# Will this change to a Trainium2 kernel pass its check?

The kernel runs 3 model parts in a row (eva02, sana, gemma270) on the 8 cores of one Trainium2 chip. It is written with Tile and Bass and kept as a source tree under src/, which a build step joins into one file. The check builds it, runs it in the instruction-level simulator with the race detector on, and compares the outputs with a reference. The source before the change passes.

## The change

~~~diff
--- a/src/eva02/attend.py
+++ b/src/eva02/attend.py
@@ -60,6 +60,9 @@
 def run(m, L):
     peaks.whole(m, L, 0, (0, 2))
     peaks.half(m, L, 1, 0, (4, 5))
+    for tile in (2, 3):
+        qkv.project_v(m, L, tile)
+    qkv.keep_v(m, L, 0, m.act)
     qkv.project(m, L, "q", 4, 5, 6, 7)
     qkv.correct(m, L, "q", 1)
     rope.products_beside(m, L, "q", 1, 0)
@@ -70,9 +73,10 @@
         qkv.project_v(m, L, tile)
     peaks.join(m, L, 1)
     peaks.half(m, L, 2, 0, (5, 4))
+    scores(m, L, 1)
     for tile in (6, 7):
         qkv.project_v(m, L, tile)
-    qkv.keep_v(m, L, 1, m.act)
+    qkv.keep_v(m, L, 1, m.dve)
     L.early_free = [L.v_done]
     m.stream.done("e_qkv", L.v_done)
     L.mixT_at = []
@@ -83,7 +87,7 @@
                 peaks.join(m, L, tile + 1)
             if tile + 2 < TILES:
                 peaks.half(m, L, tile + 2, 0)
-        scores(m, L, s + 1)
+            scores(m, L, s + 1)
         if tile == 1:
             rope.combine(m, L, "q", 1, peaks.next_bank(L), m.act)
         values(m, L, s)
--- a/src/eva02/layer.py
+++ b/src/eva02/layer.py
@@ -36,28 +36,27 @@
     qkv.project(m, L, "k", 3)
     norm_in.token_parts(m, L, 0)
     rope.over_std(m, L, 0, dve)
-    norm_in.stats(m, L, 5, 6)
+    norm_in.stats(m, L, 5, 6, 7)
     norm_in.turn_token_parts(m, L, 0, 6, act)
     norm_in.turn(m, L, 5, act)
     rope.tables(m, L, 0, (6, 7), (act, act))
-    cols.turn(7)
     qkv.project(m, L, "k", 4)
     norm_in.turn(m, L, 6, act)
+    qkv.project(m, L, "k", 5)
+    norm_in.turn(m, L, 7, act)
+    norm_in.join(m, L, 1)
+    norm_in.scale(m, L, "v", pool, strided)
     norm_in.weight_sums(m, L, "qk", strided, 7)
     qkv.project(m, L, "q", 0, 1)
+    cols.turn(6)
     norm_in.weight_parts(m, L, "qk", cols, 7)
-    norm_in.stats(m, L, 7)
-    qkv.project(m, L, "k", 5)
-    norm_in.turn(m, L, 7, act)
+    qkv.project(m, L, "k", 6)
     norm_in.turn_weight_parts(m, L, "qk", 7, act)
-    norm_in.join(m, L, 1)
-    norm_in.scale(m, L, "v", pool, strided)
+    norm_in.token_parts(m, L, 1)
+    rope.over_std(m, L, 1, dve)
     qkv.project(m, L, "q", 2, 3)
-    qkv.project(m, L, "k", 6)
     for n in "kq":
         qkv.correct(m, L, n, 0)
-    norm_in.token_parts(m, L, 1)
-    rope.over_std(m, L, 1, dve)
     qkv.project(m, L, "k", 7)
     norm_in.turn_token_parts(m, L, 1, 6, act)
     norm_in.weight_sums(m, L, "v", strided, 7)
@@ -68,15 +67,12 @@
     norm_in.turn_weight_parts(m, L, "v", 1, act)
     rope.products(m, L, "q", 0, 1)
     rope.combine(m, L, "k", 0, 3, act)
+    rope.products(m, L, "k", 1, 2)
     for tile in (0, 1):
         qkv.project_v(m, L, tile)
-    rope.products(m, L, "k", 1, 2)
     rope.combine(m, L, "q", 0, 5, act)
-    for tile in (2, 3):
-        qkv.project_v(m, L, tile)
     rope.combine(m, L, "k", 1, 4, act)
     m.preload("Exp")
-    qkv.keep_v(m, L, 0, act)
 def rest(m, L, cols, rows, with_half, meanwhile):
     clear_old(m, L)
     marks = project.project(m, L, rows)
--- a/src/schedule.py
+++ b/src/schedule.py
@@ -51,19 +51,18 @@
         hello = m.exchange.hello(E.arm_at["k", 1])
         attend.run(m, E)
         m.preload("Silu")
-        m.stream.issue(upto="e_o2")
-        tokens.load_own(m, E)
-        rows.load(m.sp, ROWS)
-        scols.load(m.sp)
-        gcols.load(m.sp)
+        small = [lambda: rows.load(m.sp, ROWS), lambda: scols.load(m.sp), lambda: gcols.load(m.sp), lambda: tokens.load_own(m, E)]
+        for load, upto in zip(small, ("e_gate0", "e_up0", "e_gate1", "e_up1")):
+            m.stream.issue(upto=upto)
+            load()
         m.stream.issue(upto=m.stream.loads[14].name)
         m.sp.wait(hello)
+        load_cache(m, G, "k", E.early_free)
         project.trade(m, E)
         scols.turn(3)
         gcols.turn(4)
         turn_keys = lambda groups, banks, lane=m.act: [cache.turn_keys(m, G, n, bank, lane) for n, bank in zip(groups, banks)]
-        beside_norm = lambda i: i and turn_keys((0, 1, 2, 3), (2, 3, 7, 2))
-        load_cache(m, G, "k", [E.recv_at, *E.early_free])
+        beside_norm = lambda i: turn_keys(*(((0, 1, 2), (4, 5, 6)), ((3, 4, 5), (2, 3, 7)))[i])
         eva02.rest(m, E, cols, rows, lambda half, mark: norm_in.moments(m, S, half, mark), beside_norm)
         load_cache(m, G, "v", [E.recv_at, E.own_free])
         m.stream.issue(upto="s_up0")
@@ -72,9 +71,9 @@
         there = []
         def beside_norm():
             there.append(m.exchange.to_first("y0", y0_all, E.y, E.y_at))
-            turn_keys((4, 5, 6), (6, 0, 1))
+            turn_keys((6, 7), (6, 0))
         def beside_state():
-            turn_keys((7, 8, 9), (4, 5, 6), m.dve)
+            turn_keys((8, 9), (4, 5), m.dve)
             gemma_tables.build(m, G, gcols)
         sana.to_norm(m, S, scols, rows, beside_norm, beside_state)
         m.stream.issue()
~~~

## Review

The diff moves the load_cache call for k ahead of project.trade and drops E.recv_at from its waits, and it interleaves the small loads with the stream. This look at src/schedule.py, named in the diff, asks what load_cache writes, on which queue, and what the waits in its argument order.

~~~text
$ cat -n src/schedule.py | sed -n '1,80p'
1	from concourse import mybir
2	from src.common import consts, order
3	from src.common.arena import Shelf
4	from src.common.exchange import Exchange
5	from src.common.machine import Machine
6	from src.common.stream import Stream
7	from src.eva02 import attend, layer as eva02, project, tokens
8	from src.eva02.plan import Plan as EvaPlan, loads as eva_loads
9	from src.gemma270 import cache, layer as gemma, tables as gemma_tables
10	from src.gemma270.plan import Plan as GemmaPlan, cols as gemma_cols, load_cache, loads as gemma_loads
11	from src.sana import layer as sana, norm_in
12	from src.sana.plan import Plan as SanaPlan, loads as sana_loads
13	EVA_COLS = [("eva02_g_m", 8), ("eva02_b_m", 8), ("eva02_g_hid", 11), ("eva02_b_hid", 11), ("eva02_b_q", 1), ("eva02_b_k", 1), ("eva02_b_v", 1)]
14	SANA_COLS = [("sana_g_a", 9), ("sana_b_a", 9), ("sana_g_m", 9), ("sana_b_m", 9), ("sana_b_q", 9), ("sana_b_mup", 12)]
15	ROWS = [("eva02_b_gate", 0, 0), ("sana_b_o", 0, 1344), ("eva02_b_up", 32, 0), ("sana_b_mdown", 32, 1344)]
16	ROWS += [("sana_b_k", 64, 0), ("sana_b_v", 64, 1152), ("eva02_b_o", 96, 0), ("eva02_b_down", 96, 1024)]
17	def store(nc, pid, out, sent, own, a=0, b=128):
18	    if a == 0:
19	        nc.sync.dma_start(out=order.blocks(out[:, :])[0], in_=own)
20	    target = out[:, :].rearrange("(p s) d -> p s d", s=8)
21	    source = sent.rearrange("(s p) d -> p s d", s=8)
22	    nc.sync.dma_start(out=target[a:b, 1:8], in_=source[a:b, 1:8], cond=pid == 0)
23	def program(tc, ins, outs):
24	    nc = tc.nc
25	    y0_all = nc.dram_tensor("y0_all", [1024, 1024], outs[0].dtype)[:, :]
26	    y1_all = nc.dram_tensor("y1_all", [1024, 1152], outs[0].dtype)[:, :]
27	    m = Machine(tc, ins)
28	    m.stream, m.exchange = Stream(m), Exchange(m)
29	    m.stream.plan(eva_loads(ins) + sana_loads(ins) + gemma_loads(ins))
30	    E = EvaPlan(m)
31	    S = SanaPlan(m, E.y)
32	    G = GemmaPlan(m, S.y)
33	    shelf = Shelf(m.sbuf, "c", "const")
34	    consts.place(m, shelf)
35	    cols = consts.Columns(m, shelf, "e", EVA_COLS)
36	    scols = consts.Columns(m, shelf, "s", SANA_COLS)
37	    gcols = consts.Columns(m, shelf, "g", gemma_cols())
38	    rows = consts.Rows(m, shelf, 2496)
39	    strided = consts.Strided(m, shelf, "eva02_g_a", "eva02_b_a")
40	    with m.section("eva02"):
41	        consts.load(m, m.act)
42	        tokens.load_all(m, E, lambda: strided.load(m.sp))
43	        consts.build(m)
44	        for x in (cols, scols, gcols):
45	            x.clear()
46	        cols.load(m.sp)
47	        eva02.begin(m, E)
48	        eva02.fill(m, E)
49	        rows.clear()
50	        eva02.projections(m, E, cols, strided)
51	        hello = m.exchange.hello(E.arm_at["k", 1])
52	        attend.run(m, E)
53	        m.preload("Silu")
54	        m.stream.issue(upto="e_o2")
55	        tokens.load_own(m, E)
56	        rows.load(m.sp, ROWS)
57	        scols.load(m.sp)
58	        gcols.load(m.sp)
59	        m.stream.issue(upto=m.stream.loads[14].name)
60	        m.sp.wait(hello)
61	        project.trade(m, E)
62	        scols.turn(3)
63	        gcols.turn(4)
64	        turn_keys = lambda groups, banks, lane=m.act: [cache.turn_keys(m, G, n, bank, lane) for n, bank in zip(groups, banks)]
65	        beside_norm = lambda i: i and turn_keys((0, 1, 2, 3), (2, 3, 7, 2))
66	        load_cache(m, G, "k", [E.recv_at, *E.early_free])
67	        eva02.rest(m, E, cols, rows, lambda half, mark: norm_in.moments(m, S, half, mark), beside_norm)
68	        load_cache(m, G, "v", [E.recv_at, E.own_free])
69	        m.stream.issue(upto="s_up0")
70	    with m.section("sana"):
71	        m.preload("Gelu_apprx_tanh")
72	        there = []
73	        def beside_norm():
74	            there.append(m.exchange.to_first("y0", y0_all, E.y, E.y_at))
75	            turn_keys((4, 5, 6), (6, 0, 1))
76	        def beside_state():
77	            turn_keys((7, 8, 9), (4, 5, 6), m.dve)
78	            gemma_tables.build(m, G, gcols)
79	        sana.to_norm(m, S, scols, rows, beside_norm, beside_state)
80	        m.stream.issue()
~~~

The printed lines show that load_cache comes from src/gemma270/plan.py (line 10) and is called with E.recv_at and E.early_free at line 66; they do not show what it writes or its queue. This look at the Gemma plan asks where the k cache is placed, and how the waits argument is used.

~~~text
$ cat -n src/gemma270/plan.py | sed -n '1,80p'
1	import concourse.bass as bass
2	from src.common.arena import BF16, FP32, Shelf
3	from src.common.machine import Batch
4	from src.common.stream import Load, ktiles
5	from src.gemma270 import config as C
6	class Plan:
7	    def __init__(self, m, y1):
8	        self.y1 = y1
9	        s = m.sbuf
10	        self.k = s.place("g_k", [128, C.SEQS, C.TILES, 2, 128], BF16, "early", 0)
11	        self.v = s.place("g_v", [128, C.SEQS, C.TILES, 2, 128], BF16, "early", 17408)
12	        w = Shelf(s, "g", "work", 33792)
13	        self.one_plus = w.put("one_plus", [128, 20], FP32)
14	        self.gain = w.put("gain", [128, 5, 2], FP32)
15	        self.rot = w.put("rot", [128, 2, 5, 2], FP32)
16	        self.xT = w.put("xT", [128, C.KT, 2], FP32)
17	        self.sq = w.put("sq", [128, 80], FP32)
18	        self.rstd = w.put("rstd", [128, 5], FP32)
19	        self.diag = w.put("diag", [128, 6, 16], FP32)
20	        self.tmp = w.put("tmp", [128, 80], FP32)
21	        self.h = w.put("h", [128, C.KT, 2], BF16)
22	        self.xsq = w.put("xsq", [128, C.KT, 10], FP32)
23	        self.qkv = w.put("qkv", [128, 12, 2], FP32)
24	        self.a = w.put("a", [128, 5, 2, 2], FP32)
25	        self.b = w.put("b", [128, 5, 2, 2], FP32)
26	        self.q16 = w.put("q16", [128, 2, 2, 4], BF16)
27	        self.k16 = w.put("k16", [128, 2, 2], BF16)
28	        self.s = w.put("s", [128, 2, C.TILES + 1, 4], FP32)
29	        self.p = w.put("p", [128, 2, C.TILES + 1, 4], BF16)
30	        self.peak = w.put("peak", [128, 8], BF16)
31	        self.diag16 = w.put("diag16", [128, 8], BF16)
32	        self.top = w.put("top", [128, 8], FP32)
33	        self.sums = w.put("sums", [128, 8], FP32)
34	        self.fresh = w.put("fresh", [128, 2, 2, 4], FP32)
35	        self.mix = w.put("mix", [128, 8, 2], BF16)
36	        self.y = w.put("y", [128, C.KT, 2], FP32)
37	        self.xm = w.put("xm", [128, C.KT, 2], FP32)
38	        self.h2 = w.put("h2", [128, C.KT, C.TOKENS], BF16)
39	        self.gelu = w.put("gelu", [128, 2, C.TOKENS], FP32)
40	        self.hid = w.put("hid", [128, 2, C.TOKENS], BF16)
41	        self.part = w.put("part", [128, C.KT, C.TOKENS], FP32)
42	        self.fin = w.put("fin", [128, C.KT, C.TOKENS], FP32)
43	        self.xs = w.put("xs", [128, C.KT, C.TOKENS], FP32)
44	        self.xrow = w.put("xrow", [128, C.D], FP32)
45	        self.rows = w.put("rows", [128, C.D], BF16)
46	        self.all = m.exchange.box("g_all", [128, 8, C.KT, 2], FP32)
47	        self.parts = m.exchange.box("g_parts", [128, 8, C.KT * C.TOKENS], FP32)
48	def cols():
49	    n = lambda x: "gemma270_" + x
50	    return [(n("g_a"), 5), (n("g_a2"), 5), (n("g_m"), 5), (n("g_m2"), 5), (n("g_qn"), 2), (n("g_kn"), 2), (n("cos"), 1), (n("sin"), 1)]
51	def loads(ins):
52	    w = {k: ins["gemma270_w_" + k] for k in ("q", "k", "v", "o", "gate", "up", "down")}
53	    return [
54	        Load("g_q0", [(0, [128, 5, 640], ktiles(w["q"], 0, 640))]),
55	        Load("g_q1k", [(0, [128, 5, 384], ktiles(w["q"], 640, 1024)), (1920, [128, 5, 256], ktiles(w["k"], 0, 256))]),
56	        Load("g_vg", [(0, [128, 5, 256], ktiles(w["v"], 0, 256)), (1280, [128, 5, 256], ktiles(w["gate"], 0, 256))]),
57	        Load("g_o0", [(0, [128, 5, 640], ktiles(w["o"], 0, 640, (0, 640)))]),
58	        Load("g_o1d", [(0, [128, 3, 640], ktiles(w["o"], 0, 640, (640, 1024))), (1920, [128, 2, 640], ktiles(w["down"], 0, 640))]),
59	        Load("g_up", [(0, [128, 5, 256], ktiles(w["up"], 0, 256))]),
60	    ]
61	def load_cache(m, L, which, after):
62	    m.sp.wait(*after)
63	    L.kv_at = getattr(L, "kv_at", {})
64	    for n, dst in ((which, getattr(L, which)),):
65	        for b in range(C.SEQS):
66	            batch = Batch(m.tc, f"cache_{n}{b}")
67	            src = m.ins[f"gemma270_{n}_past"][bass.ds(m.pid + 8 * b, 1), 0, :, :].squeeze(0)
68	            batch.add(m.sp, dst[:, b, :, :, :].rearrange("p t f e -> p t (f e)"), src.rearrange("(t p) e -> p t e", p=128))
69	            L.kv_at[n, b] = batch.all
~~~

load_cache waits on its marks on m.sp and then writes g_k, placed at early offset 0, with g_v at 17408 (src/gemma270/plan.py lines 10, 11, 61-69). The E in the call is EvaPlan from src/eva02/plan.py by line 8 of src/schedule.py. This look asks which EVA tiles share region early.

~~~text
$ cat -n src/eva02/plan.py | sed -n '1,80p'
1	from src.common.arena import BF16, FP32, Shelf
2	from src.eva02 import config as C
3	from src.common.stream import Load, ktiles
4	class Plan:
5	    def __init__(self, m):
6	        s, place = m.sbuf, m.sbuf.place
7	        self.x = place("e_x", [128, 8, C.D], BF16, "early", 0)
8	        self.xT = place("e_xT", [128, C.KT, C.TOKENS], BF16, "early", 16384)
9	        w = Shelf(s, "e", "work")
10	        self.trigT = w.put("trigT", [128, 2, C.TOKENS], BF16)
11	        self.t = w.put("t", [128, 3, 2, 512], BF16)
12	        wg = w.put("wg", [128, 3, C.KT, 128], BF16)
13	        self.wg = {n: wg[:, i, :, :] for i, n in enumerate("qkv")}
14	        self.ax = w.put("ax", [128, C.TOKENS], BF16)
15	        self.aw = w.put("aw", [128, 3, 128], BF16)
16	        self.cw = w.put("cw", [128, 3, 128], BF16)
17	        self.bias = w.put("bias", [128, 3], FP32)
18	        self.arm = {"q": w.put("qa", [128, C.TOKENS], BF16), "k": w.put("ka", [128, C.TOKENS], BF16)}
19	        self.peaks = w.put("peaks", [128, C.TOKENS], BF16)
20	        self.spread = w.put("spread", [128, 8, 128], BF16)
21	        self.minus = w.put("minus", [128, 128], BF16)
22	        self.va = w.put("va", [128, 8, 2, 66], BF16)
23	        self.p = w.put("p", [128, 3, C.TOKENS], BF16)
24	        self.wide = self.p[:, 0, :].rearrange("p (t i d) -> p t i d", t=8, i=2)
25	        self.cx = self.p[:, 2, :].rearrange("p (t n) -> p t n", t=8)
26	        self.peak = w.put("peak", [128, 8, 2, 2], FP32)
27	        self.over = w.put("over", [128, 8, 2], FP32)
28	        self.mix = w.put("mix", [128, 8, 128], BF16)
29	        self.trig = w.put("trig", [128, 2, 8, 32], BF16)
30	        self.xstats = w.put("xstats", [128, 8, 2, 6], FP32)
31	        self.mv = w.put("mv", [128, 8, 2], FP32)
32	        self.rstd = w.put("rstd", [128, 8], FP32)
33	        self.std = w.put("std", [128, 8], FP32)
34	        assert w.at <= 40576, w.at
35	        self.mixT = place("e_mixT", [128, C.TOKENS], BF16, "work", 40576)
36	        self.own = place("e_own", [128, C.D], BF16, "early", 32768)
37	        self.recv = m.exchange.box("e_recv", [128, 8, 128], BF16)
38	        f = Shelf(s, "f", "work")
39	        self.x1 = f.put("x1", [128, C.D], FP32)
40	        self.z = f.put("z", [128, C.D], BF16)
41	        self.zT = [f.put("zT", [128, C.KT, 128], BF16), m.exchange.box("f_zT_peer", [128, C.KT, 128], BF16)]
42	        self.silu = f.put("silu", [128, 2, C.CHUNK], FP32)
43	        self.hid = f.put("hid", [128, 2, C.HID], FP32)
44	        self.zh = f.put("zh", [128, 2, C.HID], BF16)
45	        self.y = f.put("y", [128, C.D], BF16)
46	        self.zhT = f.put("zhT", [128, 2, C.HID_KT, 128], BF16)
47	        self.part = f.put("part", [128, C.D], BF16)
48	        self.stats = [f.put(f"stats{g}", [128, C.HID_CHUNKS, 6], FP32) for g in range(2)]
49	        self.half = f.put("half", [128, 2, 2], FP32)
50	        self.both = f.put("both", [128, 2, 4], FP32)
51	        self.theirs = f.put("theirs", [128, 2, 2], FP32)
52	        self.hrstd = f.put("hrstd", [128, 2], FP32)
53	        self.half_peer = [m.exchange.box(f"f_half_peer{g}", [128, 2], FP32) for g in range(2)]
54	        self.part_peer = m.exchange.box("f_part_peer", [128, C.D], BF16)
55	        self.ffn_shelf = f
56	def loads(ins):
57	    w = {k: ins["eva02_w_" + k] for k in ("q", "k", "v", "o", "gate", "up", "down")}
58	    out = [Load("e_qkv", [])]
59	    for i, (a, b) in enumerate(((0, 3), (3, 6), (6, 8))):
60	        out.append(Load(f"e_o{i}", [(0, [128, b - a, C.D], ktiles(w["o"][a * 128 : b * 128, :], 0, C.D))]))
61	    for c in range(C.HID_CHUNKS):
62	        for n in ("gate", "up"):
63	            out.append(Load(f"e_{n}{c}", [(0, [128, C.KT, C.CHUNK], ktiles(w[n], c * C.CHUNK, (c + 1) * C.CHUNK))]))
64	    for i in range(3):
65	        out.append(Load(f"e_down{i}", [(0, [128, 3, C.D], ktiles(w["down"][i * 384 : (i + 1) * 384, :], 0, C.D))]))
66	    tail = [(0, [128, 1, C.D], ktiles(w["down"][1152:1280, :], 0, C.D)), (C.D, [128, 1, C.D], ktiles(w["down"][C.HID - 128 :, :], 0, C.D))]
67	    out.append(Load("e_down3", tail))
68	    return out
~~~

The diff changes src/eva02/attend.py at three hunks; among the changes, keep_v for half 0 moves into run, scores for step 1 moves earlier, and the scores call in the loop becomes conditional. This look at that file asks what run orders and what early_free holds.

~~~text
$ cat -n src/eva02/attend.py | sed -n '1,80p'
1	from concourse import mybir
2	from src.eva02 import peaks, qkv, rope
3	OP = mybir.AluOpType
4	ACT = mybir.ActivationFunctionType
5	SUMS = 7
6	TILES = 8
7	def scores(m, L, step):
8	    tile, part = divmod(step, 2)
9	    pair = 2 * ((step + 1) % 2)
10	    at = slice(tile * 128, (tile + 1) * 128)
11	    for h in range(2):
12	        m.bank_wait(pair + h)
13	    for j in range(4):
14	        key = (4 * part + j) * 128
15	        for h in range(2):
16	            out = m.psum.bank(pair + h)[:, j * 128 : (j + 1) * 128]
17	            q, k = (L.arm[n][peaks.rows(h), :] for n in "qk")
18	            m.nc.tensor.matmul(out, k[:, key : key + 128], q[:, at], start=j == 0, stop=False, skip_group_check=True)
19	    m.pe.wait(L.row_at[tile])
20	    for h in range(2):
21	        row = L.peaks[peaks.rows(h), at].unsqueeze(1).to_broadcast([64, 4, 128])
22	        inst = m.nc.tensor.matmul(m.psum.bank(pair + h), L.minus[peaks.rows(h), :], row, start=False, stop=True, skip_group_check=True)
23	    m.act.wait(m.pe.mark(inst), L.p_free[step % 3])
24	    src = m.psum.banks(pair, 2).rearrange("p a b -> p (a b)")
25	    mark = m.act.mark(m.nc.scalar.activation(L.p[:, step % 3, :], src, ACT.Exp, bias=m.const["zero"][:, 0:1], scale=0.125))
26	    m.bank_free(mark, pair, pair + 1)
27	    L.p_at[step % 3] = mark
28	def values(m, L, step):
29	    tile, part = divmod(step, 2)
30	    m.pe.wait(L.p_at[step % 3], L.va_at, L.row_at.get(tile + 1) if part else None)
31	    if part == 0:
32	        m.bank_wait(SUMS)
33	    for j in range(4):
34	        for h in range(2):
35	            out = m.psum.bank(SUMS)[:, h * 65 : h * 65 + 65]
36	            at = h * 512 + j * 128
37	            inst = m.nc.tensor.matmul(
38	                out, L.p[:, step % 3, at : at + 128], L.va[:, 4 * part + j, h, 0:65], start=part + j + h == 0, stop=part == 1 and j == 3, skip_group_check=True
39	            )
40	    L.p_free[step % 3] = m.pe.mark(inst)
41	def divide(m, L, tile):
42	    v, dve = m.nc.vector, m.dve
43	    dve.wait(L.p_free[(2 * tile + 1) % 3])
44	    src = m.psum.bank(SUMS, 130).rearrange("p (h e) -> p h e", e=65)
45	    over = L.over[:, tile, :]
46	    dve.wait(dve.mark(v.reciprocal(over, src[:, :, 64])))
47	    out = L.mix[:, tile, :].rearrange("p (h e) -> p h e", h=2)
48	    L.mix_at[tile] = dve.mark(v.tensor_tensor(out, src[:, :, 0:64], over.unsqueeze(2).to_broadcast([128, 2, 64]), OP.mult))
49	    m.bank_free(L.mix_at[tile], SUMS)
50	def turn_mix(m, L, tiles, bank, lane):
51	    m.pe.wait(*(L.mix_at[tile] for tile in tiles))
52	    m.bank_wait(bank)
53	    ps = m.psum.half_words(bank, 128 * len(tiles))
54	    for i, tile in enumerate(tiles):
55	        inst = m.nc.tensor.transpose(ps[:, i * 128 : (i + 1) * 128], L.mix[:, tile, :], m.const["eye"])
56	    lane.wait(m.pe.mark(inst))
57	    copy = m.nc.scalar.copy if lane is m.act else m.nc.vector.tensor_copy
58	    L.mixT_at.append(lane.mark(copy(L.mixT[:, tiles[0] * 128 : tiles[-1] * 128 + 128], ps)))
59	    m.bank_free(L.mixT_at[-1], bank)
60	def run(m, L):
61	    peaks.whole(m, L, 0, (0, 2))
62	    peaks.half(m, L, 1, 0, (4, 5))
63	    qkv.project(m, L, "q", 4, 5, 6, 7)
64	    qkv.correct(m, L, "q", 1)
65	    rope.products_beside(m, L, "q", 1, 0)
66	    peaks.half(m, L, 1, 1, (0, 1))
67	    peaks.move(m, L, 0, 4, True, m.act)
68	    scores(m, L, 0)
69	    for tile in (4, 5):
70	        qkv.project_v(m, L, tile)
71	    peaks.join(m, L, 1)
72	    peaks.half(m, L, 2, 0, (5, 4))
73	    for tile in (6, 7):
74	        qkv.project_v(m, L, tile)
75	    qkv.keep_v(m, L, 1, m.act)
76	    L.early_free = [L.v_done]
77	    m.stream.done("e_qkv", L.v_done)
78	    L.mixT_at = []
79	    for tile in range(TILES):
80	        s = 2 * tile
~~~

Region early holds e_x at 0, e_xT from 16384 and e_own at 32768 (src/eva02/plan.py lines 7, 8, 36), so g_k from 0 can cover e_x and the head of e_xT; early_free is L.v_done (src/eva02/attend.py line 76). run continues past line 80: this look asks how the loop orders scores, peaks and values.

~~~text
$ cat -n src/eva02/attend.py | sed -n '79,110p'
79	    for tile in range(TILES):
80	        s = 2 * tile
81	        if tile:
82	            if tile + 1 < TILES:
83	                peaks.join(m, L, tile + 1)
84	            if tile + 2 < TILES:
85	                peaks.half(m, L, tile + 2, 0)
86	        scores(m, L, s + 1)
87	        if tile == 1:
88	            rope.combine(m, L, "q", 1, peaks.next_bank(L), m.act)
89	        values(m, L, s)
90	        if tile + 1 < TILES:
91	            peaks.move(m, L, tile + 1, SUMS, False, m.act if tile < 6 else m.dve)
92	        if tile + 2 < TILES:
93	            peaks.half(m, L, tile + 2, 1)
94	        if tile + 1 < TILES:
95	            scores(m, L, s + 2)
96	        if tile == 6:
97	            turn_mix(m, L, (0, 1, 2, 3, 4, 5), 4, m.dve)
98	        values(m, L, s + 1)
99	        divide(m, L, tile)
100	    turn_mix(m, L, (6, 7), 5, m.dve)
~~~

In the loop, scores for step s + 1 sits at line 86 outside the condition on tile and rope.combine for q half 1 follows at line 88. rope.products_beside (line 65) and rope.combine come from src/eva02/rope.py. This look asks which tiles rope reads and writes, and whether any lie in region early under g_k.

~~~text
$ cat -n src/eva02/rope.py | sed -n '1,80p'
1	from concourse import mybir
2	from src.eva02.qkv import BANKS
3	OP = mybir.AluOpType
4	def over_std(m, L, g, lane):
5	    at = slice(g * 4, g * 4 + 4)
6	    lane.wait(L.trig_at, L.rstd_at[g])
7	    over = L.rstd[:, at].unsqueeze(2).unsqueeze(3).to_broadcast([128, 4, 32, 2])
8	    for i in range(2):
9	        dst = L.wide[:, at, i, :].rearrange("p t (d r) -> p t d r", r=2)
10	        L.wide_at[g] = lane.mark(lane.e.tensor_tensor(dst, L.trig[:, i, at, :].unsqueeze(3).to_broadcast([128, 4, 32, 2]), over, OP.mult))
11	def tables(m, L, g, banks, lanes):
12	    m.pe.wait(L.wide_at[g], m.const["eye_at"])
13	    L.tables_at[g] = []
14	    for i, (bank, lane) in enumerate(zip(banks, lanes)):
15	        copy = m.nc.scalar.copy if lane is m.act else m.nc.vector.tensor_copy
16	        m.bank_wait(bank)
17	        for t in range(4):
18	            for h in range(2):
19	                out = m.psum.bank(bank)[64 * h : 64 * h + 64, t * 128 : (t + 1) * 128]
20	                inst = m.nc.tensor.matmul(out, L.wide[:, 4 * g + t, i, :], m.const["eye"], start=True, stop=True)
21	        lane.wait(m.pe.mark(inst))
22	        L.tables_at[g].append(lane.mark(copy(L.trigT[:, i, g * 512 : (g + 1) * 512], m.psum.bank(bank))))
23	        m.bank_free(L.tables_at[g][-1], bank)
24	def products(m, L, n, g, slot):
25	    v, dve = m.nc.vector, m.dve
26	    dve.wait(L.raw_at[n, g], L.tables_at[g], L.turn_free.get(slot))
27	    x = m.psum.bank(BANKS[n, g]).unsqueeze(1).to_broadcast([128, 2, 512])
28	    done = dve.mark(v.tensor_tensor(L.t[:, slot, :, :], x, L.trigT[:, :, g * 512 : (g + 1) * 512], OP.mult))
29	    L.products_at[n, g] = (slot, done)
30	    m.bank_free(done, BANKS[n, g])
31	def products_beside(m, L, n, g, slot):
32	    at, g_ = slice(g * 512, (g + 1) * 512), m.nc.gpsimd
33	    m.act.wait(L.raw_at[n, g])
34	    x = L.x[:, 0, 0:512]
35	    copied = m.act.mark(m.nc.scalar.copy(x, m.psum.bank(BANKS[n, g])))
36	    m.bank_free(copied, BANKS[n, g])
37	    m.pool.wait(copied, L.tables_at[g], L.turn_free.get(slot))
38	    for i in range(2):
39	        done = m.pool.mark(g_.tensor_tensor(L.t[:, slot, i, :], x, L.trigT[:, i, at], OP.mult))
40	    L.products_at[n, g] = (slot, done)
41	def combine(m, L, n, g, bank, lane):
42	    at, t = slice(g * 512, (g + 1) * 512), m.nc.tensor
43	    slot, done = L.products_at[n, g]
44	    m.pe.wait(done, m.const["eye_at"])
45	    m.bank_wait(bank)
46	    t.matmul(m.psum.bank(bank), m.const["eye"], L.t[:, slot, 0, :], start=True, stop=False)
47	    summed = L.turn_free[slot] = m.pe.mark(t.matmul(m.psum.bank(bank), m.const["swap"], L.t[:, slot, 1, :], start=False, stop=True))
48	    lane.wait(summed)
49	    copy = m.nc.scalar.copy if lane is m.act else m.nc.vector.tensor_copy
50	    L.arm_at[n, g] = lane.mark(copy(L.arm[n][:, at], m.psum.bank(bank)))
51	    m.bank_free(L.arm_at[n, g], bank)
~~~

rope.products_beside lets ACT write and GpSimd read L.x[:, 0, 0:512], e_x at early 0 (src/eva02/rope.py lines 34-39), the start of g_k; its done mark goes to combine at line 44. Which other waits on, or settings of, v_done, products_at, early_free, recv_at, turn_free and hello are there in src/, and which lines call on m.pool?

~~~text
$ grep -rnE 'v_done|products_at|early_free|recv_at|turn_free|hello|own_free|v_free|va_at|pool\b' src
src/schedule.py:51:        hello = m.exchange.hello(E.arm_at["k", 1])
src/schedule.py:60:        m.sp.wait(hello)
src/schedule.py:66:        load_cache(m, G, "k", [E.recv_at, *E.early_free])
src/schedule.py:68:        load_cache(m, G, "v", [E.recv_at, E.own_free])
src/common/norm.py:5:    g, pool = m.nc.gpsimd, m.pool
src/common/norm.py:6:    pool.wait(after, m.const["ones_at"])
src/common/norm.py:7:    pool.wait(pool.mark(g.tensor_scalar(out, var, eps, None, OP.add)))
src/common/norm.py:8:    return pool.mark(g.tensor_tensor(out, out, m.const["minus_half"][:, 0 : out.shape[1]], OP.pow))
src/common/machine.py:46:        self.pool = Lane(tc, nc.gpsimd, "pool")
src/common/machine.py:48:        self.lanes = (self.pe, self.act, self.dve, self.pool, self.sp)
src/common/consts.py:31:        c["ones_at"] = m.pool.mark(nc.gpsimd.memset(c[name], value))
src/common/consts.py:32:    m.pool.wait(c["ones_at"])
src/common/consts.py:33:    m.pool.mark(nc.gpsimd.tensor_tensor(c["spare"][:, 0:1], c["ones32"][:, 0:1], c["minus_half"][:, 0:1], OP.pow))
src/common/consts.py:46:        self.zeroed = self.m.pool.mark(self.m.nc.gpsimd.memset(self.t, 0.0))
src/common/consts.py:71:        self.zeroed = self.m.pool.mark(self.m.nc.gpsimd.memset(self.raw, 0.0))
src/common/exchange.py:31:        m.pool.wait(*after)
src/common/exchange.py:35:    def hello(self, after):
src/common/exchange.py:36:        out = self.box("hello", [128, 8, 2], FP32)
src/common/exchange.py:37:        return self.spread("hello", out, self.m.const["zero"][:, 0:2], [after], repeat="R p c -> S p R c")
src/common/exchange.py:41:        m.pool.wait(*after)
src/common/exchange.py:51:        m.pool.wait(*after)
src/common/exchange.py:73:        self.m.pool.wait(*self.sent.values(), *arrivals)
src/gemma270/rms.py:19:    m.pool.wait(mean)
src/gemma270/rms.py:20:    return r, m.pool.mark(m.nc.gpsimd.tensor_tensor(r, r, m.const["minus_half"][0:n, 0:1], OP.pow))
src/eva02/layer.py:5:    g, pool = m.nc.gpsimd, m.pool
src/eva02/layer.py:6:    pool.mark(g.memset(L.cx, 0.0))
src/eva02/layer.py:7:    pool.mark(g.memset(L.cw, 0.0))
src/eva02/layer.py:8:    pool.mark(g.memset(L.minus, -1.0))
src/eva02/layer.py:9:    L.filled = pool.mark(g.memset(L.spread, 0.0))
src/eva02/layer.py:10:    L.va_ones = pool.mark(g.memset(L.va, 1.0))
src/eva02/layer.py:17:    for name in ("raw_at", "products_at", "turn_free", "arm_at", "scored", "rounded", "row_at", "peak_at", "mix_at"):
src/eva02/layer.py:22:    act, dve, pool = m.act, m.dve, m.pool
src/eva02/layer.py:30:    norm_in.scale(m, L, "q", pool, strided)
src/eva02/layer.py:54:    norm_in.scale(m, L, "v", pool, strided)
src/eva02/project.py:7:    L.recv_at = m.exchange.spread("mix", L.recv, L.mixT, L.mixT_at, rearrange="R p (S t) -> S p R t")
src/eva02/project.py:15:        marks.append(dense.group(m, half, 512, lambda k: L.recv[:, k, :], lambda k: views[k // 3][:, k % 3, cols], range(8), bias, lambda k: L.recv_at))
src/eva02/project.py:27:        L.own_free = done
src/eva02/rope.py:26:    dve.wait(L.raw_at[n, g], L.tables_at[g], L.turn_free.get(slot))
src/eva02/rope.py:29:    L.products_at[n, g] = (slot, done)
src/eva02/rope.py:37:    m.pool.wait(copied, L.tables_at[g], L.turn_free.get(slot))
(54 lines in all)
~~~

hello is issued before attend.run (src/schedule.py lines 51-52), and recv_at is set by the trade over mixT_at (src/eva02/project.py line 7); the listing was cut at 40 of 54 lines, so v_done's setting was not shown. In src/eva02/qkv.py, where run calls keep_v, which engine gives v_done, and what are BANKS?

~~~text
$ cat -n src/eva02/qkv.py | sed -n '1,75p'
1	from concourse import mybir
2	from src.eva02 import norm_in
3	OP = mybir.AluOpType
4	ACT = mybir.ActivationFunctionType
5	BANKS = {("k", 0): 3, ("k", 1): 4, ("q", 0): 5, ("q", 1): 6}
6	def project(m, L, n, *tiles):
7	    for tile in tiles:
8	        g, i = divmod(tile, 4)
9	        if i == 0:
10	            m.bank_wait(BANKS[n, g])
11	        m.pe.wait(L.xT_at[tile], L.wg_at[n])
12	        out = m.psum.bank(BANKS[n, g])[:, i * 128 : (i + 1) * 128]
13	        for k in range(8):
14	            m.nc.tensor.matmul(out, L.wg[n][:, k, :], L.xT[:, k, tile * 128 : (tile + 1) * 128], start=i + k == 0, stop=False, skip_group_check=True)
15	def correct(m, L, n, g):
16	    m.pe.wait(L.ax_at[g], L.aw_at[n])
17	    at, i = slice(g * 512, (g + 1) * 512), norm_in.NAMES.index(n)
18	    L.raw_at[n, g] = m.pe.mark(m.nc.tensor.matmul(m.psum.bank(BANKS[n, g]), L.aw[:, i, :], L.ax[:, at], start=False, stop=True, skip_group_check=True))
19	def project_v(m, L, tile):
20	    bank, at = 7 - tile // 4, slice(tile * 128, (tile + 1) * 128)
21	    if tile % 4 == 0:
22	        m.bank_wait(bank)
23	    m.pe.wait(L.xT_at[tile], L.wg_at["v"], L.ax_at[tile // 4], L.aw_at["v"])
24	    out = m.psum.bank(bank)[:, (tile % 4) * 128 : (tile % 4 + 1) * 128]
25	    for k in range(8):
26	        m.nc.tensor.matmul(out, L.xT[:, k, at], L.wg["v"][:, k, :], start=k == 0, stop=False)
27	    L.v_done = m.pe.mark(m.nc.tensor.matmul(out, L.ax[:, at], L.aw[:, 2, :], start=False, stop=True))
28	def keep_v(m, L, g, lane):
29	    lane.wait(L.v_done, L.va_ones, L.rstd_at[g])
30	    bank, tiles = 7 - g, range(4 * g, 4 * g + 4)
31	    src = m.psum.bank(bank).rearrange("p (t h e) -> p t h e", t=4, h=2)
32	    if lane is m.act:
33	        for tile in tiles:
34	            out = L.va[:, tile, :, 0:64]
35	            L.va_at = m.act.mark(m.nc.scalar.activation(out, src[:, tile % 4, :, :], ACT.Identity, bias=m.const["zero"][:, 0:1], scale=L.rstd[:, tile : tile + 1]))
36	    else:
37	        over = L.rstd[:, tiles[0] : tiles[-1] + 1].unsqueeze(2).to_broadcast([128, 4, 64])
38	        for h in range(2):
39	            L.va_at = lane.mark(lane.e.tensor_tensor(L.va[:, tiles[0] : tiles[-1] + 1, h, 0:64], src[:, :, h, :], over, OP.mult))
40	    m.bank_free(L.va_at, bank)
~~~

v_done is a PE mark (src/eva02/qkv.py line 27), and project_v for tile 4 takes bank 6, which bank_free(copied) in products_beside released, so it follows ACT's copy; GpSimd's reads stay open. In src/eva02, which lines use GpSimd, m.sp, e_x as L.x or products_at, and is there a mark besides combine that follows those reads?

~~~text
$ grep -rnE 'pool|gpsimd|m\.sp|L\.x\b|products_at|products_beside|early_free|sync\.' src/eva02
src/eva02/tokens.py:12:        b.add(m.sp, out, in_)
src/eva02/tokens.py:17:        L.x_at.append(load(f"x_{s}", L.x[:, s, :], x[s]))
src/eva02/tokens.py:24:            load_trig(m, L, m.sp)
src/eva02/tokens.py:27:    m.pid = m.nc.sync.partition_id()
src/eva02/tokens.py:29:    b.add(m.sp, L.own, order.blocks(m.ins["eva02_x"][:, :])[bass.ds(m.pid, 1)].squeeze(0))
src/eva02/norm_in.py:12:            L.stats_at = dve.mark(v.bn_stats(L.xstats[:, t, h, :], L.x[:, t, h * 512 : (h + 1) * 512]))
src/eva02/norm_in.py:92:        inst = m.nc.tensor.transpose(out[:, k * 128 : (k + 1) * 128], L.x[:, t, k : C.D : 8], m.const["eye"])
src/eva02/layer.py:5:    g, pool = m.nc.gpsimd, m.pool
src/eva02/layer.py:6:    pool.mark(g.memset(L.cx, 0.0))
src/eva02/layer.py:7:    pool.mark(g.memset(L.cw, 0.0))
src/eva02/layer.py:8:    pool.mark(g.memset(L.minus, -1.0))
src/eva02/layer.py:9:    L.filled = pool.mark(g.memset(L.spread, 0.0))
src/eva02/layer.py:10:    L.va_ones = pool.mark(g.memset(L.va, 1.0))
src/eva02/layer.py:17:    for name in ("raw_at", "products_at", "turn_free", "arm_at", "scored", "rounded", "row_at", "peak_at", "mix_at"):
src/eva02/layer.py:22:    act, dve, pool = m.act, m.dve, m.pool
src/eva02/layer.py:30:    norm_in.scale(m, L, "q", pool, strided)
src/eva02/layer.py:54:    norm_in.scale(m, L, "v", pool, strided)
src/eva02/rope.py:29:    L.products_at[n, g] = (slot, done)
src/eva02/rope.py:31:def products_beside(m, L, n, g, slot):
src/eva02/rope.py:32:    at, g_ = slice(g * 512, (g + 1) * 512), m.nc.gpsimd
src/eva02/rope.py:34:    x = L.x[:, 0, 0:512]
src/eva02/rope.py:37:    m.pool.wait(copied, L.tables_at[g], L.turn_free.get(slot))
src/eva02/rope.py:39:        done = m.pool.mark(g_.tensor_tensor(L.t[:, slot, i, :], x, L.trigT[:, i, at], OP.mult))
src/eva02/rope.py:40:    L.products_at[n, g] = (slot, done)
src/eva02/rope.py:43:    slot, done = L.products_at[n, g]
src/eva02/attend.py:65:    rope.products_beside(m, L, "q", 1, 0)
src/eva02/attend.py:76:    L.early_free = [L.v_done]
src/eva02/hidden.py:17:    m.pool.wait(summed)
src/eva02/hidden.py:18:    return m.pool.mark(m.nc.gpsimd.tensor_tensor(out, out, m.const["minus_half"][:, 0:1], OP.pow))
~~~

In src/eva02 the greps show no further GpSimd line in attend and combine alone reading products_at, and load_own adds m.sp's DMA to L.own without a printed wait (src/eva02/tokens.py lines 27-29). m.stream.issue on the sp side remains: src/common/stream.py, imported at src/schedule.py line 6, must show which marks it waits for.

~~~text
$ cat -n src/common/stream.py | sed -n '1,75p'
1	from src.common import arena
2	from src.common.arena import BF16
3	def ktiles(w, a, b, rows=None):
4	    lo, hi = rows or (0, w.shape[0])
5	    return w[lo:hi, a:b].rearrange("(k p) n -> p k n", p=128)
6	class Load:
7	    def __init__(self, name, parts):
8	        self.name, self.parts = name, parts
9	        self.ready = self.freed = self.slot = None
10	        self.after = ()
11	class Stream:
12	    def __init__(self, m):
13	        self.m = m
14	        ring = m.sbuf.place("ring", [128, arena.SLOTS, arena.SLOT_BYTES // 2], BF16, "ring", 0)
15	        self.slots = [ring[:, i, :] for i in range(arena.SLOTS)]
16	        self.sems = [m.tc.alloc_semaphore(f"slot{i}") for i in range(arena.SLOTS)]
17	        self.level = [0] * arena.SLOTS
18	        self.loads, self.issued, self.by_name = [], 0, {}
19	    def plan(self, loads):
20	        for load in loads:
21	            i = len(self.loads)
22	            load.slot = i % arena.SLOTS
23	            self.level[load.slot] += 16 * len(load.parts)
24	            load.ready = (self.sems[load.slot], self.level[load.slot], None)
25	            self.loads.append(load)
26	            self.by_name[load.name] = load
27	    def view(self, load, part):
28	        at, shape, _ = load.parts[part]
29	        n = 1
30	        for d in shape[1:]:
31	            n *= d
32	        flat = self.slots[load.slot][0 : shape[0], at : at + n]
33	        return flat if len(shape) == 2 else flat.rearrange("p (a b) -> p a b", b=shape[2])
34	    def use(self, name, part=0):
35	        load = self.by_name[name]
36	        self.m.pe.wait(load.ready)
37	        return self.view(load, part)
38	    def use_all(self, name, n):
39	        load = self.by_name[name]
40	        self.m.pe.wait(load.ready)
41	        tiles = sum(shape[1] for _, shape, _ in load.parts)
42	        return self.slots[load.slot][:, 0 : tiles * n].rearrange("p (k n) -> p k n", n=n)
43	    def done(self, name, mark):
44	        self.by_name[name].freed = mark
45	    def hold(self, name, *marks):
46	        self.by_name[name].after = marks
47	    def issue(self, upto=None):
48	        lane = self.m.sp
49	        while self.issued < len(self.loads):
50	            i = self.issued
51	            load = self.loads[i]
52	            if i >= arena.SLOTS:
53	                lane.wait(self.loads[i - arena.SLOTS].freed)
54	            lane.wait(*load.after)
55	            for part, (_, _, source) in enumerate(load.parts):
56	                lane.e.dma_start(out=self.view(load, part), in_=source).then_inc(self.sems[load.slot], 16)
57	            self.issued += 1
58	            if load.name == upto:
59	                return
~~~

stream.issue waits for the freed mark of the load arena.SLOTS earlier and for load.after (src/common/stream.py lines 52-54); src/eva02/attend.py line 77 sets e_qkv's freed mark to v_done, which is no GpSimd mark. src/common/machine.py line 46 builds the GpSimd Lane: does Lane.wait add any ordering for overlapping memory beyond the named marks?

~~~text
$ cat -n src/common/machine.py | sed -n '1,80p'
1	from contextlib import contextmanager
2	from concourse import mybir
3	from src.common import arena
4	class Lane:
5	    def __init__(self, tc, engine, name):
6	        self.e = engine
7	        self.sem = tc.alloc_semaphore(f"{name}_count")
8	        self.n, self.seen, self.section = 0, {}, None
9	    def enter(self, section):
10	        self.n, self.section = 0, section
11	        self.seen = {k: v for k, v in self.seen.items() if k[1] is None}
12	    def mark(self, inst):
13	        inst.then_inc(self.sem, 1)
14	        self.n += 1
15	        return (self.sem, self.n, self.section)
16	    @property
17	    def so_far(self):
18	        return (self.sem, self.n, self.section)
19	    def wait(self, *marks):
20	        for m in marks:
21	            if isinstance(m, list):
22	                self.wait(*m)
23	            elif m is not None and m[2] in (None, self.section):
24	                sem, value, section = m
25	                key = (id(sem), section)
26	                if self.seen.get(key, 0) < value:
27	                    self.e.wait_ge(sem, value)
28	                    self.seen[key] = value
29	class Batch:
30	    def __init__(self, tc, name):
31	        self.sem = tc.alloc_semaphore(name)
32	        self.n = 0
33	    def add(self, lane, out, in_):
34	        lane.e.dma_start(out=out, in_=in_).then_inc(self.sem, 16)
35	        self.n += 16
36	    @property
37	    def all(self):
38	        return (self.sem, self.n, None)
39	class Machine:
40	    def __init__(self, tc, ins):
41	        nc = tc.nc
42	        self.tc, self.nc, self.ins = tc, nc, ins
43	        self.pe = Lane(tc, nc.tensor, "pe")
44	        self.act = Lane(tc, nc.scalar, "act")
45	        self.dve = Lane(tc, nc.vector, "dve")
46	        self.pool = Lane(tc, nc.gpsimd, "pool")
47	        self.sp = Lane(tc, nc.sync, "sp")
48	        self.lanes = (self.pe, self.act, self.dve, self.pool, self.sp)
49	        self.sbuf = arena.Sbuf(nc)
50	        self.psum = arena.Psum(nc)
51	        self.const = {}
52	        self.stream = None
53	        self.exchange = None
54	    @contextmanager
55	    def section(self, name):
56	        done = {}
57	        for lane in self.lanes:
58	            lane.enter(name)
59	        self.psum.free = [None] * 8
60	        before = {i.name for i in self.nc.all_instructions()}
61	        with self.tc.tile_critical(name=name, done=done):
62	            self.also, self.named = {}, []
63	            yield self
64	            body = [i for i in self.nc.all_instructions() if i.name not in before]
65	            mine = [*self.sbuf.touched(body), self.psum.t[:], *self.named]
66	            for lane in self.lanes[:4]:
67	                if lane.n:
68	                    done[(lane.sem, lane.n)] = mine
69	            for (sem, value, _), tensors in self.also.items():
70	                done[(sem, value)] = tensors
71	    def preload(self, function):
72	        self.nc.scalar.preload_act_table(getattr(mybir.ActivationFunctionType, function))
73	    def bank_wait(self, bank):
74	        self.pe.wait(self.psum.free[bank])
75	    def bank_free(self, mark, *banks):
76	        for b in banks:
77	            self.psum.free[b] = mark
~~~

Lane.wait emits wait_ge just for the marks it is given (src/common/machine.py lines 19-28); Tile's own lowering inside tile_critical was not shown. hello is a further mark that sp waits for ahead of the k load: in src/common/exchange.py, which line 35 of the listing named, what does its returned mark cover, on which engine are its sends?

~~~text
$ cat -n src/common/exchange.py | sed -n '1,60p'
1	from concourse.replica_groups import get_cc_xor_peer_info, get_hbm_peer
2	from src.common.arena import FP32, WIDTH
3	ARMS, CORES = 128, 8
4	ENGINES = 8
5	def route_to_first(logical):
6	    peer = get_cc_xor_peer_info(logical, logical % CORES)
7	    mask, kept = peer.peer_dma_mask, 0
8	    for bit in range(16):
9	        if mask >> bit & 1 and kept.bit_count() < ENGINES:
10	            kept |= 1 << bit
11	    assert kept.bit_count() == ENGINES
12	    return peer.peer_pid, peer.peer_routing_id, kept
13	class Exchange:
14	    PAIR_ENGINES = 16
15	    def __init__(self, m):
16	        self.m = m
17	        self.at = 0
18	        self.sent = {}
19	    def box(self, name, shape, dtype):
20	        n = WIDTH[dtype]
21	        for d in shape[1:]:
22	            n *= d
23	        t = self.m.sbuf.place(name, shape, dtype, "mail", self.at)
24	        self.at += -(-n // 32) * 32
25	        return t
26	    def semaphores(self, name):
27	        return self.m.tc.alloc_semaphore(f"{name}_there"), self.m.tc.alloc_semaphore(f"{name}_here")
28	    def spread(self, name, out, in_, after, **pattern):
29	        m = self.m
30	        there, here = self.semaphores(name)
31	        m.pool.wait(*after)
32	        m.nc.gpsimd.remote_dma_broadcast_einops(out, in_, remote_sem=there, local_sem=here, **pattern)
33	        self.sent[name] = (here, m.nc.gpsimd.remote_dma_broadcast_local_sem_inc, None)
34	        return (there, 16, None)
35	    def hello(self, after):
36	        out = self.box("hello", [128, 8, 2], FP32)
37	        return self.spread("hello", out, self.m.const["zero"][:, 0:2], [after], repeat="R p c -> S p R c")
38	    def to_peer(self, name, out, in_, after):
39	        m, g = self.m, self.m.nc.gpsimd
40	        there, here = self.semaphores(name)
41	        m.pool.wait(*after)
42	        for arm in g.switch_core_id(n=ARMS):
43	            peer = get_hbm_peer(arm.pa)
44	            assert peer.peer_dma_mask.bit_count() == self.PAIR_ENGINES
45	            g.remote_dma(out, in_, there, here, peer.peer_pid, peer.peer_routing_id, peer.peer_dma_mask)
46	        self.sent[name] = (here, self.PAIR_ENGINES, None)
47	        return (there, self.PAIR_ENGINES, None)
48	    def to_first(self, name, whole, in_, after):
49	        m, g = self.m, self.m.nc.gpsimd
50	        there, here = self.semaphores(name)
51	        m.pool.wait(*after)
52	        for arm in g.switch_core_id(n=ARMS):
53	            rank = arm.logical % CORES
54	            if rank:
55	                g.remote_dma(whole[rank * 128 : (rank + 1) * 128, :], in_, there, here, *route_to_first(arm.logical))
56	            else:
57	                g.sem_inc(here, ENGINES)
58	        self.sent[name] = (here, ENGINES, None)
59	        m.named.append(whole)
60	        return there
~~~

hello's mark counts broadcast arrivals, and its send stands on GpSimd before attend.run (src/common/exchange.py lines 28-37, src/schedule.py lines 51-52), so it does not cover products_beside. No mark read on sp before the moved k load follows GpSimd's reads of e_x. Does the check report this as a data race on the changed kernel?

## Verdict

1. The change moves load_cache for k ahead of project.trade and drops E.recv_at, leaving E.early_free, which is [L.v_done].
2. g_k is placed at early 0 (gemma270/plan.py line 10), and e_x also at early 0 (eva02/plan.py line 7). In products_beside ACT copies q half 1 into L.x[:, 0, 0:512], and GpSimd reads it twice (rope.py lines 34-39).
3. Before: recv_at follows mixT_at (project.py line 7). That follows the attention of tiles 4 to 7, and PE waits for GpSimd's done mark in combine (rope.py line 44, attend.py line 88).
4. Now: v_done is a PE mark (qkv.py line 27). project_v for tile 4 takes bank 6, freed by ACT's copy, so the copy is covered. The GpSimd reads are not: combine stands after early_free is set. sp also waits for hello, sent before attend.run. Lane.wait adds nothing else.
5. keep_v: va_at is now DVE's mark alone, but values(0) waits for p_at[0], a later ACT mark than keep_v(0), so that read is ordered. scores(1) writes p slot 1, not slots 0 or 2 that wide and cx use.
6. Open: the norm_in and layer.py reordering, the key-turn banks, the PSUM use inside peaks, and Tile's own lowering were not read. They weigh less than the unordered DMA write over e_x, which likely is reported as a data race.

Forecast: data race.

## The check

~~~text
tile_stack_eva02_sana_gemma270.py: 43 modules, 1976 lines
E   concourse.bass_interp.WorkerRaceCondition: Worker process crashed during simulation: 3 (exit code 1)
E   Worker 3 raised bass_rust.RaceCondition: Single-core race (core 2)
E   WRITE(timed_kernel/g_k_159) without proper synchronization with prior op READ(timed_kernel/e_x_95) which is Pool instruction #39, but this WRITE is only synchronized with Pool instructions through #37. The current op is SDMA packets on HWDGE queue of SP (qSPDynamicHW) engines 0,1,2,3,4,5,6,7,8,9,10,11,12,13,14,15 (#63 on engine 0).
E   Prior Instruction I-821 :  PL TensorTensor out=[dt.bfloat16@timed_kernel/e_t_98_set+512:[[3072, 128], [1, 512]]] in=[dt.bfloat16@timed_kernel/e_x_95_set:[[8192, 128], [1, 512]], dt.bfloat16@timed_kernel/e_trigT_97_set+1536:[[2048, 128], [1, 512]]] op=AluOpType.mult  update:S[pool_count]++1 layer=timed_kernel
E   Current Instruction I-1427 :  SP DMACopy out=[dt.bfloat16@timed_kernel/g_k_159_set:[[8704, 128], [256, 17], [1, 256]], R64[SP_bcreg0_lo:SP_bcreg0_hi]] in=[dt.bfloat16@gemma270_k_past_set:R[SP_tmp_5866][[1024, 32], [32768, 17], [1, 1024]], R64[SP_bcreg0_lo:SP_bcreg0_hi]] queue=qSPDynamicHW mode=Copy oob_is_err=True cce_op=AluOpType.bypass single_packet=False dst_dge_shape=(262144, 4, 512, 17, 1048576, 32, 0, 1) ant_dge_precooked=False  update:S[cache_k0]+=16 layer=timed_kernel
E   Prior READ AP: PhysicalAccessPattern(ap=[[8192, 128], [1, 512]], offset=0, dtype=dt.bfloat16, dynamic_ap_info=None, memref='timed_kernel/e_x_95', memsetref='timed_kernel/e_x_95_set', shape_register=None, bass_ap=None)
E   Current WRITE AP: PhysicalAccessPattern(ap=[[34816, 32], [256, 17], [8704, 4], [1, 256]], offset=0, dtype=dt.bfloat16, dynamic_ap_info=None, memref='timed_kernel/g_k_159', memsetref='timed_kernel/g_k_159_set', shape_register=None, bass_ap=None)
E   Shadow view of prior READ:24
E   Shadow view of current WRITE:825
E   Prior Instruction Traceback:
E     File "test_sim_stack_eva02_sana_gemma270.py", line 1161, in test_tile_stack_eva02_sana_gemma270
E       _rtest()
E     File "test_sim_stack_eva02_sana_gemma270.py", line 867, in test_tile_stack_eva02_sana_gemma270
E       _ret = tile_stack_eva02_sana_gemma270_kernel(tc, ins, outs)
E     File "src/main.py:12, in tile_stack_eva02_sana_gemma270_kernel
E       schedule__program(tc, ins, outs)
E     File "src/schedule.py:52, in schedule__program
E       eva02_attend__run(m, E)
E     File "src/eva02/attend.py:68, in eva02_attend__run
E       eva02_rope__products_beside(m, L, "q", 1, 0)
E     File "src/eva02/rope.py:39, in eva02_rope__products_beside
E       done = m.pool.mark(g_.tensor_tensor(L.t[:, slot, i, :], x, L.trigT[:, i, at], eva02_rope__OP.mult))
E   Current Instruction Traceback:
E     File "test_sim_stack_eva02_sana_gemma270.py", line 1161, in test_tile_stack_eva02_sana_gemma270
E       _rtest()
E     File "test_sim_stack_eva02_sana_gemma270.py", line 867, in test_tile_stack_eva02_sana_gemma270
E       _ret = tile_stack_eva02_sana_gemma270_kernel(tc, ins, outs)
E     File "src/main.py:12, in tile_stack_eva02_sana_gemma270_kernel
E       schedule__program(tc, ins, outs)
E     File "src/schedule.py:60, in schedule__program
E       gemma270_plan__load_cache(m, G, "k", E.early_free)
E     File "src/gemma270/plan.py:68, in gemma270_plan__load_cache
E       batch.add(m.sp, dst[:, b, :, :, :].rearrange("p t f e -> p t (f e)"), src.rearrange("(t p) e -> p t e", p=128))
E     File "src/common/machine.py:34, in add
E       lane.e.dma_start(out=out, in_=in_).then_inc(self.sem, 16)
E   caused by RuntimeError: in instruction I-1427: OpDebugInfo(OpDebugInfoData { op_name: None, tensorizer_id: None, filename: Some("tile_stack_eva02_sana_gemma270.py"), lineno: Some(169), bass_funcname: Some("common_machine__Batch.add"), kernel_name: Some("test_tile_stack_eva02_sana_gemma270:timed_kernel"), 
1 failed
~~~

## Finding the cause

The output answers that it is a data race: SP's DMA into g_k meets Pool instruction #39's read of e_x from src/eva02/rope.py line 39, synchronized just through #37. Mark done belongs to that read. Do other accesses to L.xT, the second tile under g_k, come from engines that v_done does not follow?

~~~text
$ grep -rnE '\.xT\b|x_at|\.own\b|xT_at' src/eva02
src/eva02/tokens.py:6:    L.x_at, L.w_at = [], {}
src/eva02/tokens.py:17:        L.x_at.append(load(f"x_{s}", L.x[:, s, :], x[s]))
src/eva02/tokens.py:29:    b.add(m.sp, L.own, order.blocks(m.ins["eva02_x"][:, :])[bass.ds(m.pid, 1)].squeeze(0))
src/eva02/norm_in.py:10:        dve.wait(L.x_at[t])
src/eva02/norm_in.py:32:    L.cx_at[g] = dve.mark(v.tensor_tensor(cx[:, :, 4], std, cx[:, :, 3], OP.subtract))
src/eva02/norm_in.py:36:    m.pe.wait(L.cx_at[g], m.const["eye_at"])
src/eva02/norm_in.py:42:    L.ax_at[g] = lane.mark(copy(m, lane)(L.ax[:, g * 512 : (g + 1) * 512], out))
src/eva02/norm_in.py:43:    m.bank_free(L.ax_at[g], bank)
src/eva02/norm_in.py:88:    m.pe.wait(L.x_at[t], m.const["eye_at"])
src/eva02/norm_in.py:94:    dst = L.xT[:, :, t * 128 : (t + 1) * 128]
src/eva02/norm_in.py:95:    L.xT_at[t] = lane.mark(copy(m, lane)(dst, out.rearrange("p (k t) -> p k t", k=C.KT)))
src/eva02/norm_in.py:96:    m.bank_free(L.xT_at[t], bank)
src/eva02/layer.py:15:    for name in ("joined_at", "std_at", "rstd_at", "cx_at", "ax_at", "wg_at", "aw_at", "xT_at", "wide_at", "tables_at"):
src/eva02/layer.py:17:    for name in ("raw_at", "products_at", "turn_free", "arm_at", "scored", "rounded", "row_at", "peak_at", "mix_at"):
src/eva02/project.py:7:    L.recv_at = m.exchange.spread("mix", L.recv, L.mixT, L.mixT_at, rearrange="R p (S t) -> S p R t")
src/eva02/project.py:8:    warm.keep(m, 6, 6, *L.mixT_at)
src/eva02/project.py:25:        done = m.dve.mark(m.nc.vector.tensor_tensor(L.x1[:, cols], m.psum.bank(half), L.own[:, cols], OP.add))
src/eva02/plan.py:8:        self.xT = place("e_xT", [128, C.KT, C.TOKENS], BF16, "early", 16384)
src/eva02/plan.py:36:        self.own = place("e_own", [128, C.D], BF16, "early", 32768)
src/eva02/attend.py:48:    L.mix_at[tile] = dve.mark(v.tensor_tensor(out, src[:, :, 0:64], over.unsqueeze(2).to_broadcast([128, 2, 64]), OP.mult))
src/eva02/attend.py:49:    m.bank_free(L.mix_at[tile], SUMS)
src/eva02/attend.py:51:    m.pe.wait(*(L.mix_at[tile] for tile in tiles))
src/eva02/attend.py:58:    L.mixT_at.append(lane.mark(copy(L.mixT[:, tiles[0] * 128 : tiles[-1] * 128 + 128], ps)))
src/eva02/attend.py:59:    m.bank_free(L.mixT_at[-1], bank)
src/eva02/attend.py:82:    L.mixT_at = []
src/eva02/qkv.py:11:        m.pe.wait(L.xT_at[tile], L.wg_at[n])
src/eva02/qkv.py:14:            m.nc.tensor.matmul(out, L.wg[n][:, k, :], L.xT[:, k, tile * 128 : (tile + 1) * 128], start=i + k == 0, stop=False, skip_group_check=True)
src/eva02/qkv.py:16:    m.pe.wait(L.ax_at[g], L.aw_at[n])
src/eva02/qkv.py:23:    m.pe.wait(L.xT_at[tile], L.wg_at["v"], L.ax_at[tile // 4], L.aw_at["v"])
src/eva02/qkv.py:26:        m.nc.tensor.matmul(out, L.xT[:, k, at], L.wg["v"][:, k, :], start=k == 0, stop=False)
~~~

Apart from sp's x and own loads, the listed xT accesses are copies that PE awaits by xT_at and matmuls before v_done, so just the e_x read lacks a wait. beside_norm, left open in the review, is passed to eva02.rest: where in src/eva02/layer.py does it run?

~~~text
$ cat -n src/eva02/layer.py | sed -n '20,99p'
20	    L.p_at, L.p_free = [None] * 3, [None] * 3
21	def projections(m, L, cols, strided):
22	    act, dve, pool = m.act, m.dve, m.pool
23	    warm.keep(m, 7, 4, m.const["hot_at"])
24	    norm_in.stats(m, L, 0, 1)
25	    norm_in.scale(m, L, "k", dve, strided)
26	    for tile in (0, 1, 2):
27	        norm_in.turn(m, L, tile, act)
28	    norm_in.stats(m, L, 2, 3)
29	    qkv.project(m, L, "k", 0, 1)
30	    norm_in.scale(m, L, "q", pool, strided)
31	    norm_in.turn(m, L, 3, act)
32	    qkv.project(m, L, "k", 2)
33	    norm_in.join(m, L, 0)
34	    norm_in.stats(m, L, 4)
35	    norm_in.turn(m, L, 4, act)
36	    qkv.project(m, L, "k", 3)
37	    norm_in.token_parts(m, L, 0)
38	    rope.over_std(m, L, 0, dve)
39	    norm_in.stats(m, L, 5, 6, 7)
40	    norm_in.turn_token_parts(m, L, 0, 6, act)
41	    norm_in.turn(m, L, 5, act)
42	    rope.tables(m, L, 0, (6, 7), (act, act))
43	    qkv.project(m, L, "k", 4)
44	    norm_in.turn(m, L, 6, act)
45	    qkv.project(m, L, "k", 5)
46	    norm_in.turn(m, L, 7, act)
47	    norm_in.join(m, L, 1)
48	    norm_in.scale(m, L, "v", pool, strided)
49	    norm_in.weight_sums(m, L, "qk", strided, 7)
50	    qkv.project(m, L, "q", 0, 1)
51	    cols.turn(6)
52	    norm_in.weight_parts(m, L, "qk", cols, 7)
53	    qkv.project(m, L, "k", 6)
54	    norm_in.turn_weight_parts(m, L, "qk", 7, act)
55	    norm_in.token_parts(m, L, 1)
56	    rope.over_std(m, L, 1, dve)
57	    qkv.project(m, L, "q", 2, 3)
58	    for n in "kq":
59	        qkv.correct(m, L, n, 0)
60	    qkv.project(m, L, "k", 7)
61	    norm_in.turn_token_parts(m, L, 1, 6, act)
62	    norm_in.weight_sums(m, L, "v", strided, 7)
63	    rope.tables(m, L, 1, (2, 0), (act, act))
64	    norm_in.weight_parts(m, L, "v", cols, 7)
65	    rope.products(m, L, "k", 0, 0)
66	    qkv.correct(m, L, "k", 1)
67	    norm_in.turn_weight_parts(m, L, "v", 1, act)
68	    rope.products(m, L, "q", 0, 1)
69	    rope.combine(m, L, "k", 0, 3, act)
70	    rope.products(m, L, "k", 1, 2)
71	    for tile in (0, 1):
72	        qkv.project_v(m, L, tile)
73	    rope.combine(m, L, "q", 0, 5, act)
74	    rope.combine(m, L, "k", 1, 4, act)
75	    m.preload("Exp")
76	def rest(m, L, cols, rows, with_half, meanwhile):
77	    clear_old(m, L)
78	    marks = project.project(m, L, rows)
79	    project.residual(m, L, marks, lambda: meanwhile(0))
80	    project.turn_own(m, L, cols)
81	    ffn.gate_up(m, L, rows)
82	    L.zh_at, L.zhT_at = {}, {}
83	    hidden.normalize(m, L, 1)
84	    meanwhile(1)
85	    warm.keep(m, 3, 3, L.half_at[1])
86	    hidden.turned(m, L, 1, cols, (4, 5, 6), (m.act, m.dve, m.act))
87	    hidden.normalize(m, L, 0)
88	    own_turned = lambda half: half == 0 and hidden.turned(m, L, 0, cols, (7, 4, 5), (m.act, m.dve, m.act))
89	    marks = ffn.down(m, L, rows, 1, 0, own_turned)
90	    part_at = pair.send_sums(m, "part", L.part_peer, L.part, C.SPANS, marks, 0)
91	    m.stream.hold("s_o0", part_at)
92	    marks = ffn.down(m, L, rows, 0, 2)
93	    L.y_at = pair.finish(m, L.x1, L.part_peer, part_at, L.y, C.SPANS, marks, 2, with_half)
~~~

The lines of rest show meanwhile(0) beside project.residual and meanwhile(1) after hidden.normalize (src/eva02/layer.py lines 79, 84), but not their banks; the diff gives the key turns 4, 5, 6 and 2, 3, 7, and what else uses these banks then stays open. The message settles the cause in the e_x read. Does the check pass once early_free also carries the done mark of products_beside?

The race detector names SP's DMA write of g_k (I-1427, cache_k0, from schedule.py line 60) against Pool instruction #39, the second tensor_tensor of rope.products_beside (rope.py line 39), which reads e_x; the write is synchronized with Pool just through #37. e_x and g_k both begin at early offset 0 (eva02/plan.py line 7, gemma270/plan.py line 10). early_free holds v_done, a PE mark; PE waits for the Pool mark in combine, called for q half 1 in tile 1 of the loop, after v_done was taken. The change's load_cache hunk in schedule.py removed E.recv_at, which followed all of attention and so that combine, and exposed the incomplete early_free. Adding the done mark kept in products_at restores the order and leaves the load ahead of the trade.

~~~diff
--- a/src/eva02/attend.py
+++ b/src/eva02/attend.py
@@ -77,7 +77,7 @@
     for tile in (6, 7):
         qkv.project_v(m, L, tile)
     qkv.keep_v(m, L, 1, m.dve)
-    L.early_free = [L.v_done]
+    L.early_free = [L.v_done, L.products_at["q", 1][1]]
     m.stream.done("e_qkv", L.v_done)
     L.mixT_at = []
     for tile in range(TILES):
~~~

SP now waits for the Pool mark of the last e_x read before the k load, so the reported race should be gone; the Pool read needs nothing from SP's later work. The kernel likely passes, while the moved key turns and their PSUM banks remain unread and could still show another fault.

~~~text
tile_stack_eva02_sana_gemma270.py: 43 modules, 1976 lines
Relative error of output 0 in the simulator: 4.548e-03
Relative error of output 1 in the simulator: 4.139e-03
Relative error of output 2 in the simulator: 5.463e-03
1 passed
~~~

## Why

In src/gemma270/plan.py g_k is placed at offset 0 of region early, where src/eva02/plan.py places e_x. rope.products_beside lets Pool read e_x (src/eva02/rope.py line 39). The change dropped E.recv_at from the k load's waits in src/schedule.py, leaving early_free with v_done, a PE mark taken before PE waits for that Pool read in rope.combine. The run raised RaceCondition on core 2: SP's DMA write of g_k was synchronized with Pool through #37, while the read was #39. Adding the products_at mark to early_free was the sole edit, and that run passed. In the two passing versions the k load waited for a mark that followed Pool's read of e_x, recv_at by way of combine or the products_at mark directly; in the failing one its waits did not reach that read.

Read before the verdict: src/schedule.py:1-80, src/gemma270/plan.py:1-80, src/eva02/plan.py:1-80, src/eva02/attend.py:1-80, src/eva02/attend.py:79-110, src/eva02/rope.py:1-80, src/eva02/qkv.py:1-75, src/common/stream.py:1-75, src/common/machine.py:1-80, src/common/exchange.py:1-60.
